# Will this change to a Trainium2 kernel pass its check?

The kernel runs 3 model parts in a row (switch, bloom560, glmedge) on the 8 cores of one Trainium2 chip. It is written with Tile and Bass and kept as a source tree under src/, which a build step joins into one file. The check builds it, runs it in the instruction-level simulator with the race detector on, and compares the outputs with a reference. The source before the change passes.

## The change

~~~diff
--- a/src/bloom560/attention.py
+++ b/src/bloom560/attention.py
@@ -9,7 +9,7 @@
 SUM = (64, 127)
 class Phase:
     def __init__(self, k, x, t, projections):
-        self.k, self.x, self.t, self.projections = k, x, t, projections
+        self.k, self.x, self.t, self.projections, self.scored = k, x, t, projections, []
         self.h, self.c = PHASES[x]
         self.q, self.key = (k.a.qb2, k.a.kb2) if self.h else (k.a.qa2, k.a.ka2)
         self.tiles, self.keys = range(4 * self.c, 4 * self.c + 4), range(4 * self.c + 4)
@@ -27,8 +27,9 @@
         return s, self.k.a.bank(2 * (s % 2), 2)
     def score(self, i):
         k, a, nc = self.k, self.k.a, self.k.nc
-        if i == self.tiles[0]:
+        if not self.scored:
             self.wait_for(Q, K)
+        self.scored.append(i)
         n, (s, out) = 128 * i + 128, self.slot()
         for x in range(0, n, 512):
             last = nc.tensor.matmul(out[:, x : min(n, x + 512)], self.q[:, 128 * i : 128 * i + 128], self.key[:, x : min(n, x + 512)], start=True, stop=True)
@@ -98,11 +99,11 @@
         k.pe.wait(nc.scalar, k.pe(last))
         mix = a.mix2[64 * self.h : 64 * self.h + 64, :, 64 * self.c : 64 * self.c + 64].rearrange("p s (b j) -> p b s j", b=2)
         self.t["sent", self.x] = k.act(nc.scalar.copy(mix, turned.rearrange("p (b s j) -> p b s j", b=2, s=8)))
-def beside(one, two, steps={}, tail=()):
+def beside(one, two, steps={}, tail=(), ahead=None):
     todo = [] if two is None else list(two.keys)
     behind = None
     for i in range(4):
-        if one is not None:
+        if one is not None and one.tiles[i] not in one.scored:
             one.score(one.tiles[i])
         for _ in range(-(-len(todo) // (4 - i))):
             j = todo.pop(0)
@@ -114,6 +115,8 @@
             steps[i]()
     if one is not None:
         one.terms()
+    if ahead is not None:
+        ahead.score(ahead.tiles[0])
     if tail:
         tail[0]()
     if two is not None:
@@ -132,14 +135,14 @@
     one.project(Q)
     one.project(V)
     idle = lambda bank: (lambda: warm(k, bank, 1))
-    beside(phases[0], None, steps={0: idle(7), 1: idle(7), 2: idle(7), 3: one.turn})
+    beside(phases[0], None, steps={0: idle(7), 1: idle(7), 2: idle(7), 3: one.turn}, ahead=phases[1])
     def keys():
         two.project(K, one.ticks[K])
         k.pe.wait(k.nc.sync, k.pe.n)
         loads()
     beside(phases[1], phases[0], steps={i: idle(7) for i in range(4)}, tail=(keys, lambda: two.project(Q, one.ticks[V])))
     free = lambda: [(k.act, t["sent", 0])]
-    beside(phases[2], phases[1], steps={1: lambda: two.project(V, free()), 2: two.turn})
+    beside(phases[2], phases[1], steps={1: lambda: two.project(V, free()), 2: two.turn}, ahead=phases[3])
     beside(phases[3], phases[2])
     beside(None, phases[3])
 
--- a/src/bloom560/plan.py
+++ b/src/bloom560/plan.py
@@ -13,7 +13,7 @@
     ),
     **stack(A0 + 22_016, ("zall2_0", [8, 6, 64], BF), ("zall2_1", [8, 6, 64], BF), ("mix2", [8, 128], BF), ("got2", [8, 128], BF)),
     **stack(A0 + 22_016, ("hid2", [32, 128], BF), ("h3t", [8, 128], BF), ("z3", [1024], BF)),
-    **stack(A0 + 38_944, ("y1b", [1024], BF), ("brow2", [2, 1024], BF), end=A0 + 45_088),
+    **stack(A0 + 38_944, ("y1b_0", [512], BF), ("y1b_1", [512], BF), ("brow2", [2, 1024], BF), end=A0 + 45_088),
     **stack(
         A0 + 47_136,
         ("slope2", [2], BF), ("ga2", [6], BF), ("ba2", [6], BF), ("gx2", [6], BF), ("bx2", [6], BF), ("ga2f", [6], F32), ("gx2f", [6], F32),
--- a/src/bloom560/sections.py
+++ b/src/bloom560/sections.py
@@ -9,11 +9,10 @@
 def begin(k):
     with section(
         k, "bloom_norm",
-        pe="ps comb back_in ident z2 vrows wraw2 ba2 wext2 bx2 zeros",
+        pe="ps comb back_in ident z2 zeros",
         act="ps y0b mv2 z2t",
-        dve="y0b st2 mv2 z2 cols bias2 qa2 qb2 ka2 kb2 v2",
+        dve="y0b st2 mv2 z2 qa2 qb2 ka2 kb2 v2",
     ):
-        prepare.biases(k)
         warm(k, 6, 6)
         front.norm(k, *combine.combine(k))
         finished(k, k.dve, "z2t", "ps")
@@ -37,9 +36,9 @@
     nc = k.nc
     with section(
         k, "bloom_mlp",
-        pe="ps zeros ones brow2 ident y0b got2 wo2 z3 h3t hid2 y1b odd3h " + " ".join(f"wu2_{i} wd2_{i}" for i in range(8)),
-        act="ps mv2 shift2 z3 h3t gm2f bm2f hid2 cols y1b r3",
-        dve="st2 mv2 shift2 z3 h3t gm2f bm2f y1b junk3 r3 odd3 odd3r odd3h strip3 own3 g3 g3f w3u",
+        pe="ps zeros ones brow2 ident y0b got2 wo2 z3 h3t hid2 y1b_0 y1b_1 odd3h " + " ".join(f"wd2_{i}" for i in range(8)),
+        act="ps mv2 shift2 z3 h3t gm2f bm2f hid2 cols r3",
+        dve="st2 mv2 shift2 z3 h3t gm2f bm2f y1b_1 junk3 r3 odd3 odd3r odd3h strip3 own3 g3 g3f w3u",
     ):
         late = load.load_down(k, (6, 7))
         gain = glm_load.load_gain(k)
@@ -50,6 +49,7 @@
         ready = outproj.norm(k, ticks)
         glm_front.own_rows(k)
         gelu = mlp.up(k, ready)
+        finished(k, k.pe, *(f"wu2_{i}" for i in range(8)))
         k.pe.wait(nc.sync, k.pe.n)
         glm_load.load_down(k)
         nc.scalar.preload_act_table_set(LN_EXP)
--- a/src/common/exchange.py
+++ b/src/common/exchange.py
@@ -14,7 +14,7 @@
             work()
 def to_rank0(k, tile, every, place):
     tc = k.tc
-    with tc.collective(replica_groups=CORES, shared_outs=[every], sems=1, stream="outputs") as cc:
+    with tc.collective(replica_groups=CORES, shared_outs=[every], sems=1, stream=tile.display_name) as cc:
         for arm in tc.SwitchCoreId([mybir.EngineType.Pool], n=128):
             rank = arm.logical % 8
             if rank:
--- a/src/glmedge/front.py
+++ b/src/glmedge/front.py
@@ -1,5 +1,6 @@
 import concourse.bass as bass
 from src.common.kernel import ACTF, ALU
+from src.common.order import finished
 from src.common.norm import mean_square
 from src.bloom560.outproj import HALVES
 from src.glmedge.config import EPS, KT, R
@@ -15,14 +16,16 @@
     nc, a, pe, v, s, dve, act = k.nc, k.a, k.pe, k.nc.vector, k.nc.scalar, k.dve, k.act
     (lo, mid), (_, hi) = HALVES
     pe.wait(v, done[0])
-    one = dve(v.tensor_copy(a.y1b[:, lo:mid], a.ps[:, lo:mid]))
+    one = dve(v.tensor_copy(a.y1b_0[:], a.ps[:, lo:mid]))
+    finished(k, dve, "y1b_0")
     dve.wait(v, one)
-    dve(mean_square(nc, v, a.junk3[:], a.y1b[:, lo:mid], R, a.r3[:, 0:1]))
+    dve(mean_square(nc, v, a.junk3[:], a.y1b_0[:], R, a.r3[:, 0:1]))
     pe.wait(s, done[1])
-    two = act(s.copy(a.y1b[:, mid:hi], a.ps[:, mid:hi]))
+    two = act(s.copy(a.y1b_1[:], a.ps[:, mid:hi]))
+    finished(k, act, "y1b_1")
     act.wait(v, two)
     dve.wait(v, dve.n)
-    dve.wait(v, dve(mean_square(nc, v, a.junk3[:], a.y1b[:, mid:hi], R, a.r3[:, 1:2])))
+    dve.wait(v, dve(mean_square(nc, v, a.junk3[:], a.y1b_1[:], R, a.r3[:, 1:2])))
     dve.wait(s, dve(v.tensor_scalar(a.r3[:, 0:1], a.r3[:, 0:1], a.r3[:, 1:2], EPS, op0=ALU.add, op1=ALU.add)))
     act.wait(s, act(s.activation(a.r3[:, 0:1], a.r3[:, 0:1], ACTF.Ln)))
     return one, two, act(s.activation(a.r3[:, 0:1], a.r3[:, 0:1], ACTF.Exp, scale=-0.5))
@@ -35,8 +38,9 @@
     k.act.wait(nc.tensor, two)
     out = a.bank(2)
     for t in range(KT):
-        for term in range(2):
-            last = nc.tensor.matmul(out[:, 16 * t : 16 * t + 16], a.y1b[0:32, t::KT], a.odd3h[0:32, term, :], start=term == 0, stop=term == 1)
+        for rows, half in ((slice(0, 64), a.y1b_0), (slice(64, 128), a.y1b_1)):
+            for term in range(2):
+                last = nc.tensor.matmul(out[rows, 16 * t : 16 * t + 16], half[0:32, t::KT], a.odd3h[0:32, term, :], start=term == 0, stop=term == 1)
     pe.wait(v, pe(last))
     dve(v.tensor_copy(a.x4own[:], out[:, 0:128].rearrange("p (k j) -> p k j", k=KT)))
 
--- a/src/glmedge/mlp.py
+++ b/src/glmedge/mlp.py
@@ -38,7 +38,7 @@
 def down(k, hid):
     nc, a, pe = k.nc, k.a, k.pe
     for n in range(4):
-        last = nc.tensor.matmul(a.bank(BANKS[n]), a.own3[0:32, :], a.y1b[0:32, 512 * (n % 2) : 512 * (n % 2) + 512], start=True, stop=False)
+        last = nc.tensor.matmul(a.bank(BANKS[n]), a.own3[0:32, :], (a.y1b_0, a.y1b_1)[n % 2][0:32, :], start=True, stop=False)
     for n in range(4):
         for m in range(FT):
             k.dve.wait(nc.tensor, hid[m // 4])
--- a/src/glmedge/plan.py
+++ b/src/glmedge/plan.py
@@ -3,7 +3,7 @@
     **stack(WO2, ("w3g", [2, 8, 768], BF), ("w3u", [2, 8, 768], BF), end=A0 + 22_016),
     **stack(WU2, ("wd3", [6, 2048], BF)),
     **stack(A0 + 22_016, ("part3", [8, 256], BF), ("parts3", [8, 256], BF)),
-    **stack(WU2 + 24_576, ("y2all", [8, 256], BF), ("y1all", [8, 1024], BF)),
+    **stack(WU2 + 24_576, ("y2all", [8, 256], BF), ("y1all_0", [8, 512], BF), ("y1all_1", [8, 512], BF)),
     **stack(A0 + 30_208, ("hid3", [6, 128], BF), ("gate3", [768], F32), ("y2b", [256], BF), ("junk3", [512], BF), ("x4own", [8, 16], BF), end=A0 + 38_400),
     **stack(A0 + 45_088, ("x4", [8, 8, 16], BF)),
     **stack(
--- a/src/glmedge/sections.py
+++ b/src/glmedge/sections.py
@@ -4,7 +4,7 @@
 def feed(k):
     with section(
         k, "glm_mlp",
-        pe="ps w3g w3u x4 own3 y1b hid3 wd3 zeros",
+        pe="ps w3g w3u x4 own3 y1b_0 y1b_1 hid3 wd3 zeros",
         act="ps gate3 part3",
         dve="ps gate3 hid3 part3",
     ):
--- a/src/schedule.py
+++ b/src/schedule.py
@@ -20,9 +20,10 @@
         exchange(k, [(a.got2[:], a.mix2[:])], rearrange=HEADS)
         store_y0 = rows_to_rank0(k, a.y0b, None, k.outs[0])
         bloom.feed(k)
+        store_y1 = rows_to_rank0(k, a.y1b_0, a.y1all_0, k.outs[1][:, 0:512])
+        on_rank0(k, lambda: (store_y0(), store_y1()))
         exchange(k, [(a.x4[:], a.x4own[:])], repeat="R p k m -> S p R k m")
-        store_y1 = rows_to_rank0(k, a.y1b, a.y1all, k.outs[1])
-        on_rank0(k, lambda: (store_y0(), store_y1()))
+        on_rank0(k, rows_to_rank0(k, a.y1b_1, a.y1all_1, k.outs[1][:, 512:1024]))
         glm.feed(k)
         exchange(k, [(a.parts3[:], a.part3[:])], rearrange="R p S f -> S p R f")
         glm.finish(k)
--- a/src/switch/front.py
+++ b/src/switch/front.py
@@ -4,9 +4,11 @@
 from src.switch.config import D, EPS, KT
 ON_ACT = (1, 3, 4, 5, 7)
 def load_x(k, half):
-    x = k.ins["switch_x"][512 * half : 512 * half + 512, :].rearrange("(p i) f -> p i f", i=4)
-    ticket = k.stream.load(k.a.x1all, k.a.x1all[:, 4 * half : 4 * half + 4, :], x)
-    return {4 * half + i: ticket for i in range(4)}
+    x, got = k.ins["switch_x"][512 * half : 512 * half + 512, :].rearrange("(p i) f -> p i f", i=4), {}
+    for i in (0, 2):
+        ticket = k.stream.load(k.a.x1all, k.a.x1all[:, 4 * half + i : 4 * half + i + 2, :], x[:, i : i + 2, :])
+        got |= {4 * half + i: ticket, 4 * half + i + 1: ticket}
+    return got
 def turn(k, got, ready, i):
     nc, a, pe = k.nc, k.a, k.pe
     nc.tensor.wait_ge(*got[i])
--- a/src/switch/route.py
+++ b/src/switch/route.py
@@ -4,65 +4,44 @@
 from src.switch.config import SLOTS, WINDOW
 def load_gates(k):
     g, st, a = k.ins["switch_gates"], k.stream, k.a
-    tickets = [st.load(a.gall, a.gall[32 * b : 32 * b + 32, :, :], src(g, 2048 * b, (8, 32), (256, 8), (1, 8))) for b in range(4)]
-    return tickets, st.load(a.gown, a.gown[:], src(g, k.pid_s * 256, (2048, 4), (8, 32), (1, 8)))
-def masks(k, got):
-    a, v, dve = k.a, k.nc.vector, k.dve
-    for ticket in (*got[0], got[1]):
-        v.wait_ge(*ticket)
-    v.tensor_scalar(a.mown[:], a.gown[:], 0.0, None, op0=ALU.not_equal)
+    for b in range(4):
+        st.load(a.gall, a.gall[32 * b : 32 * b + 32, :, :], src(g, 2048 * b, (8, 32), (256, 8), (1, 8)))
+    st.load(a.gown, a.gown[:], src(g, k.pid_s * 256, (2048, 4), (8, 32), (1, 8)))
+def sender(k):
+    nc, a, v, dve, ps = k.nc, k.a, k.nc.vector, k.dve, k.a.bank(7)
+    v.tensor_copy(a.gownf[:], a.gown[:])
+    dve.wait(nc.tensor, dve(v.tensor_scalar(a.mown[:], a.gown[:], 0.0, None, op0=ALU.not_equal)))
+    k.pe.wait(v, k.pe(nc.tensor.matmul(ps[:, 0:8], a.below[:], a.mown[:], start=True, stop=True)))
+    dve.wait(v, dve(v.scalar_tensor_tensor(a.rank[:], ps[:, 0:8], 1.0, a.mown[:], op0=ALU.add, op1=ALU.mult)))
+    dve.wait(v, dve(v.tensor_scalar(a.rank[:], a.rank[:], -1.0, None, op0=ALU.add)))
+    wide = lambda x: x.unsqueeze(2).broadcast_to([128, 8, 16])
+    for h in range(2):
+        sel, pos = a.sel[:, h, :].rearrange("p (c j) -> p c j", c=8), a.pos16[:, h, :].unsqueeze(1).broadcast_to([128, 8, 16])
+        last = v.tensor_tensor(sel, wide(a.rank[:]), pos, op=ALU.is_equal)
+    dve.wait(v, dve(last))
+    for h in range(2):
+        sel, selg = (x[:, h, :].rearrange("p (c j) -> p c j", c=8) for x in (a.sel, a.selg))
+        last = v.tensor_tensor(selg, sel, wide(a.gown[:]), op=ALU.mult)
+    return dve(last)
+def receiver(k):
+    nc, a, v, dve, pe, ps = k.nc, k.a, k.nc.vector, k.dve, k.pe, k.a.bank(7)
     dve.wait(v, dve(v.tensor_scalar(a.mall[:], a.gall[:], 0.0, None, op0=ALU.not_equal)))
     dve.wait(v, dve(v.tensor_copy(a.mine[:], a.mall[:, :, bass.ds(k.pid, 1)].rearrange("p r c -> p (r c)"))))
-    return dve(v.tensor_copy(a.mexp[:], a.mine[:].unsqueeze(2).broadcast_to([128, 8, 16])))
-def count(k, masked, free):
-    nc, a, ps = k.nc, k.a, k.a.bank(6)
-    k.dve.wait(nc.tensor, masked)
-    k.act.wait(nc.tensor, free)
-    nc.tensor.matmul(ps[:, 0:8], a.below[:], a.mown[:], start=True, stop=True)
+    dve.wait(nc.tensor, dve(v.tensor_copy(a.mexp[:], a.mine[:].unsqueeze(2).broadcast_to([128, 8, 16]))))
     nc.tensor.matmul(ps[:, 16:17], a.mexp[:].rearrange("p d j -> p (d j)"), a.ones[:, 0:1], start=True, stop=True)
-    return k.pe(nc.tensor.matmul(ps[0:1, 64:128], a.ones[:, 0:1], a.mall[:].rearrange("p r c -> p (r c)"), start=True, stop=True))
-def read_counts(k, counted):
-    a, v, dve, ps = k.a, k.nc.vector, k.dve, k.a.bank(6)
-    k.pe.wait(v, counted)
-    rank = dve(v.scalar_tensor_tensor(a.rank[:], ps[:, 0:8], 1.0, a.mown[:], op0=ALU.add, op1=ALU.mult))
+    pe.wait(v, pe(nc.tensor.matmul(ps[0:1, 64:128], a.ones[:, 0:1], a.mall[:].rearrange("p r c -> p (r c)"), start=True, stop=True)))
     v.tensor_copy(a.nrow[:, 0:1], ps[:, 16:17])
-    v.tensor_copy(a.nrowb[:, 0:1], ps[:, 16:17])
-    dve.wait(v, rank)
-    v.tensor_scalar(a.rank[:], a.rank[:], -1.0, None, op0=ALU.add)
-    return dve(v.tensor_copy(a.cnt[0:1, :], ps[0:1, 64:128]))
-def starts(k, read):
-    nc, a, v = k.nc, k.a, k.nc.vector
-    k.dve.wait(nc.tensor, read)
-    k.pe.wait(v, k.pe(nc.tensor.matmul(a.bank(6)[:, 17:18], a.blocks[:], a.nrowb[:, 0:1], start=True, stop=True)))
-    return k.dve(v.tensor_copy(a.nrow[:, 1:2], a.bank(6)[:, 17:18]))
-def sender(k, read):
-    a, g = k.a, k.nc.gpsimd
-    k.dve.wait(g, read)
-    k.pool.wait(g, k.pool(g.tensor_copy(a.gownf[:], a.gown[:])))
-    for c in range(8):
-        cols, rank = slice(16 * c, 16 * c + 16), a.rank[:, c : c + 1]
-        g.tensor_scalar(a.sel[:, :, cols], a.pos16[:], rank, None, op0=ALU.is_equal)
-        last = g.tensor_scalar(a.selg[:, :, cols], a.pos16[:], rank, a.gownf[:, c : c + 1], op0=ALU.is_equal, op1=ALU.mult)
-    k.pool(last)
-def receiver(k, started):
-    a, g, pool = k.a, k.nc.gpsimd, k.pool
-    k.dve.wait(g, started)
-    g.tensor_scalar(a.val[:, 0, :], a.row16[:], a.nrow[:, 0:1], None, op0=ALU.is_lt)
-    pool.wait(g, pool(g.tensor_scalar(a.val[:, 1, :], a.row16[:], a.nrow[:, 1:2], 1.0, op0=ALU.add, op1=ALU.add)))
-    pool.wait(g, pool(g.tensor_tensor(a.val[:, 0, :], a.val[:, 0, :], a.val[:, 1, :], op=ALU.mult)))
-    pool.wait(g, pool(g.tensor_scalar(a.val[:, 0, :], a.val[:, 0, :], -1.0, None, op0=ALU.add)))
-    g.tensor_scalar(a.compact[:, 0, :], a.count[:], a.val[:, 0, 0:1], None, op0=ALU.is_equal)
-    pool(g.tensor_scalar(a.compact[:, 1, :], a.count[:], a.val[:, 0, 1:2], None, op0=ALU.is_equal))
-def turn(k):
-    nc, a, v = k.nc, k.a, k.nc.vector
-    bank = a.bank(7, dtype=BF)
-    for h in range(2):
-        nc.tensor.transpose(bank[:, 128 * h : 128 * h + 128], a.selg[:, h, :], a.ident[:])
-        for s in range(2):
-            last = nc.tensor.transpose(bank[:, 256 + 256 * s + 128 * h : 384 + 256 * s + 128 * h], a.compact[:, h, 128 * s : 128 * s + 128], a.ident[:])
-    k.pe.wait(v, k.pe(last))
-    v.tensor_copy(a.comb[:].rearrange("p h t -> p (h t)"), bank[:, 0:256])
-    k.dve(v.tensor_copy(a.expand[:].rearrange("p s h t -> p (s h t)"), bank[:, 256:768]))
+    v.tensor_copy(a.cnt[0:1, :], ps[0:1, 64:128])
+    dve.wait(nc.tensor, dve(v.tensor_copy(a.nrowb[:, 0:1], ps[:, 16:17])))
+    pe.wait(v, pe(nc.tensor.matmul(ps[:, 17:18], a.blocks[:], a.nrowb[:, 0:1], start=True, stop=True)))
+    overflow(k)
+    dve.wait(v, dve(v.tensor_copy(a.nrow[:, 1:2], ps[:, 17:18])))
+    v.tensor_scalar(a.val[:, 0, :], a.row16[:], a.nrow[:, 0:1], None, op0=ALU.is_lt)
+    dve.wait(v, dve(v.tensor_scalar(a.val[:, 1, :], a.row16[:], a.nrow[:, 1:2], 1.0, op0=ALU.add, op1=ALU.add)))
+    dve.wait(v, dve(v.tensor_tensor(a.val[:, 0, :], a.val[:, 0, :], a.val[:, 1, :], op=ALU.mult)))
+    dve.wait(v, dve(v.tensor_scalar(a.val[:, 0, :], a.val[:, 0, :], -1.0, None, op0=ALU.add)))
+    v.tensor_scalar(a.compact[:, 0, :], a.count[:], a.val[:, 0, 0:1], None, op0=ALU.is_equal)
+    return dve(v.tensor_scalar(a.compact[:, 1, :], a.count[:], a.val[:, 0, 1:2], None, op0=ALU.is_equal))
 def overflow(k):
     a, v, dve = k.a, k.nc.vector, k.dve
     one = lambda i: a.ncmax[0:1, i : i + 1]
@@ -73,4 +52,15 @@
     dve.wait(v, dve(v.tensor_scalar(one(9), one(9), float(WINDOW), None, op0=ALU.is_gt)))
     dve.wait(v, dve(v.tensor_tensor(one(10), one(8), one(9), op=ALU.max)))
     dve(v.tensor_copy(a.flag[0:1, 0:1], one(10)))
+def turn(k, ready):
+    nc, a, v = k.nc, k.a, k.nc.vector
+    bank = a.bank(7, dtype=BF)
+    k.dve.wait(nc.tensor, ready)
+    for h in range(2):
+        nc.tensor.transpose(bank[:, 128 * h : 128 * h + 128], a.selg[:, h, :], a.ident[:])
+        for s in range(2):
+            last = nc.tensor.transpose(bank[:, 256 + 256 * s + 128 * h : 384 + 256 * s + 128 * h], a.compact[:, h, 128 * s : 128 * s + 128], a.ident[:])
+    k.pe.wait(v, k.pe(last))
+    v.tensor_copy(a.comb[:].rearrange("p h t -> p (h t)"), bank[:, 0:256])
+    k.dve(v.tensor_copy(a.expand[:].rearrange("p s h t -> p (s h t)"), bank[:, 256:768]))
 
--- a/src/switch/sections.py
+++ b/src/switch/sections.py
@@ -2,18 +2,17 @@
 from src.bloom560 import prepare
 from src.common import columns, constants
 from src.common.norm import LN_EXP
-from src.common.order import section
+from src.common.order import finished, section
 from src.common.warm import warm
 from src.switch import attention, experts, front, load, outproj, qkv, route
 def attend(k):
     nc, a = k.nc, k.a
     with section(
         k, "switch_attention",
-        pe="ps ident x1all h1t r1h r1l w_qkv mown mexp mall ones below blocks nrowb qa1 qb1 k1 p1 pt1 v1 nat1 flip",
+        pe="ps ident zeros x1all h1t r1h r1l w_qkv qa1 qb1 k1 p1 pt1 v1 nat1 flip",
         act="ps x1all junk_s r1 rb1 h1t w_qkv w_raw ga1f v1 s1 negm1 p1 pt1",
-        dve="ps ga1 gm1 ga1f gm1f x1all junk_v r1 rb1 h1t w_qkv w_raw k1 qa1 qb1 gown gall mown mall mine mexp rank nrow nrowb cnt row16 "
-        "counti bias_a bias_b s1 negm1 pt1 rec1 nat1 mix1",
-        pool=constants.ALL + " gx2 bx2 wext2 r1 r1h r1l v1 mix1 qa1 qb1 rank sel pos16 selg gown gownf row16 nrow val compact count",
+        dve="ps ga1 gm1 ga1f gm1f x1all junk_v r1 rb1 h1t w_qkv w_raw k1 qa1 qb1 row16 counti bias_a bias_b s1 negm1 pt1 rec1 nat1 mix1",
+        pool=constants.ALL + " gx2 bx2 wext2 r1 r1h r1l v1 mix1 qa1 qb1",
     ):
         nc.scalar.preload_act_table_set(LN_EXP)
         early, late = constants.build(k)
@@ -27,7 +26,8 @@
         got_x |= front.load_x(k, 1)
         got_w |= qkv.load_w(k, (2,))
         k.find_index()
-        got_g, got_b = route.load_gates(k), load.load_bias(k)
+        route.load_gates(k)
+        got_b = load.load_bias(k)
         got_m = columns.direct(k, a.gm1, "switch_g_m", 6)
         load.load_out_projection(k)
         load.load_own_tokens(k)
@@ -38,54 +38,54 @@
         bloom_load.load_out_projection(k)
         bloom_load.load_up(k, range(2))
         k.pool.wait(nc.tensor, early)
+        warm(k, 0, 4)
         ready, last = {}, {}
         for i in range(4):
             front.turn(k, got_x, ready, i)
             front.square(k, got_x, i, last)
-        rb0, r0 = front.rstd(k, 0, last)
         nc.vector.wait_ge(*got_c)
         gain = k.dve(nc.vector.tensor_copy(a.ga1f[:], a.ga1[:]))
         folded = qkv.fold_gain(k, got_w, gain, (0, 1))
+        squared = dict(last)
         for i in range(4, 8):
             front.turn(k, got_x, ready, i)
+            if i == 4:
+                rb0, r0 = front.rstd(k, 0, squared)
             front.square(k, got_x, i, last)
         k.pool.wait(nc.vector, zeros)
         qkv.project_qk(k, 0, ready, folded, rb0)
         rb1, r1 = front.rstd(k, 1, last)
         folded_v = qkv.fold_gain(k, got_w, gain, (2,))
         qkv.project_qk(k, 1, ready, folded, rb1)
-        qkv.query_b(k)
-        constants.build_rows(k, late)
-        masked = route.masks(k, got_g)
+        queries = qkv.query_b(k)
+        v0 = qkv.project_v(k, 0, folded_v, r0, ones, ready[6])
+        v1 = qkv.project_v(k, 1, folded_v, r1, ones, ready[7])
+        ready = [(k.dve, queries), (k.act, v1), (k.pool, late)]
+        attention.attention(k, {"ready": ready, "zeros": zeros, "bias": got_b})
         nc.vector.wait_ge(*got_m)
         k.dve(nc.vector.tensor_copy(a.gm1f[:], a.gm1[:]))
-        v0 = qkv.project_v(k, 0, folded_v, r0, ones, ready[6])
-        v1 = qkv.project_v(k, 1, folded_v, r1, ones, ready[7])
-        read = route.read_counts(k, route.count(k, masked, v0))
-        started = route.starts(k, read)
-        route.sender(k, read)
-        route.receiver(k, started)
-        ready = [(k.dve, read), (k.act, v1), (k.pool, late)]
-        attention.attention(k, {"ready": ready, "zeros": zeros, "bias": got_b})
+        constants.build_rows(k, late)
 def dispatch(k):
     a = k.a
     with section(
         k, "switch_dispatch",
-        pe="ps ident selg compact xo got1 wo1 sel h1 rhl zeros",
-        act="ps junk_s rr sent",
-        dve="ps comb expand ncmax cnt flag h1 rr rhl sent",
+        pe="ps ident selg compact xo got1 wo1 sel h1 rhl zeros below mown mexp ones mall blocks nrowb",
+        act="ps junk_s rr",
+        dve="ps gown gownf mown rank sel pos16 selg gall mall mine mexp nrow nrowb cnt ncmax flag row16 val compact count comb expand h1 rr rhl",
     ):
-        route.turn(k)
-        route.overflow(k)
-        warm(k, 6, 12)
+        route.sender(k)
+        warm(k, 6, 8)
         outproj.select(k, outproj.project(k))
+        finished(k, k.act, "sent")
+        finished(k, k.dve, "sent")
+        route.turn(k, route.receiver(k))
 def expert(k):
     nc, a = k.nc, k.a
     with section(
         k, "switch_experts",
-        pe="ps sent_in compact hc w_e_gate w_e_up hid1 w_e_down expand eo zeros",
-        act="ps gm1f hc relu1 eo back wraw2 ga2f wqkv2",
-        dve="ps gm1f hc relu1 hid1 eo back alibi2 slope2 slr2 counti ga2 gx2 gm2 bm2 ga2f gx2f gm2f bm2f wqkv2 wext2",
+        pe="ps sent_in compact hc w_e_gate w_e_up hid1 w_e_down expand eo zeros ident vrows wraw2 ba2 wext2 bx2",
+        act="ps gm1f hc relu1 eo wraw2 ga2f wqkv2",
+        dve="ps cols bias2 gm1f hc relu1 hid1 eo alibi2 slope2 slr2 counti ga2 gx2 gm2 bm2 ga2f gx2f gm2f bm2f wqkv2 wext2",
         pool="hid1 alibi2 counti",
     ):
         tail = k.pool(nc.gpsimd.memset(a.hid1[:, :, experts.SLOTS :], 0.0))
@@ -100,4 +100,7 @@
         for _ in aside:
             pass
         experts.expand(k, hid, experts.down(k, hid, tail))
+        finished(k, k.act, "back")
+        finished(k, k.dve, "back")
+        prepare.biases(k)
 
~~~

## Review

No result has been printed yet. The diff moves routing into dispatch, splits y1b, adds finished marks and reorders stores. It adds finished in three files and edits section lists in the three sections.py files. What do section and finished in order.py do with the tiles that are named to them?

~~~text
$ cat -n src/common/order.py | sed -n '1,32p'
1	from contextlib import contextmanager
2	class Counter:
3	    def __init__(self, tc, name, engine):
4	        self.sem, self.engine, self.n = tc.alloc_semaphore(name), engine, 0
5	        self.seen = {}
6	    def __call__(self, ins, by=1):
7	        ins.then_inc(self.sem, by)
8	        self.n += by
9	        return self.n
10	    def wait(self, engine, tick):
11	        if tick > self.seen.get(engine, 0):
12	            engine.wait_ge(self.sem, tick)
13	            self.seen[engine] = tick
14	    def reset(self):
15	        self.n, self.seen = 0, {}
16	def finished(k, counter, *names):
17	    k.early.setdefault((counter.sem, counter.n), []).extend(getattr(k.a, x)[:] for x in names)
18	@contextmanager
19	def section(k, name, **uses):
20	    counters = dict(pe=k.pe, act=k.act, dve=k.dve, pool=k.pool)
21	    for c in counters.values():
22	        c.reset()
23	    k.stream.reset()
24	    k.early, done = {}, {}
25	    with k.tc.tile_critical(name=name, done=done):
26	        yield
27	        for which, names in uses.items():
28	            c = counters[which]
29	            assert c.n, (name, which)
30	            done.setdefault((c.sem, c.n), []).extend(getattr(k.a, x)[:] for x in names.split())
31	        for key, tensors in (*k.early.items(), *k.stream.done.items()):
32	            done.setdefault(key, []).extend(tensors)
~~~

In order.py section stores each list under the counter value at the section's end, and finished under the value at its own place. The diff changes the stream argument in to_rank0 of exchange.py. How do exchange, to_rank0 and rows_to_rank0 choose streams, semaphores and shared outputs?

~~~text
$ cat -n src/common/exchange.py | sed -n '1,46p'
1	from concourse import mybir
2	from concourse.replica_groups import get_cc_xor_peer_info
3	from src.common.arena import BF
4	from src.common.kernel import CORES
5	def exchange(k, parts, **pattern):
6	    with k.tc.collective(replica_groups=CORES, shared_outs=[out for out, _ in parts], sems=len(parts) + 1) as cc:
7	        for (out, in_), sem in zip(parts, cc.sems):
8	            inc = cc.remote_dma_broadcast_einops(out, in_, remote_sem=sem, local_sem=cc.sems[-1], **pattern)
9	            cc.wait_inc(sem, inc, acquire=[out])
10	            cc.wait_inc(cc.sems[-1], k.nc.gpsimd.remote_dma_broadcast_local_sem_inc, acquire_for_writing=[in_], block_collective=True)
11	def on_rank0(k, work):
12	    for arm in k.tc.SwitchCoreId([mybir.EngineType.SP], n=128):
13	        if arm.logical % 8 == 0:
14	            work()
15	def to_rank0(k, tile, every, place):
16	    tc = k.tc
17	    with tc.collective(replica_groups=CORES, shared_outs=[every], sems=1, stream="outputs") as cc:
18	        for arm in tc.SwitchCoreId([mybir.EngineType.Pool], n=128):
19	            rank = arm.logical % 8
20	            if rank:
21	                peer = get_cc_xor_peer_info(arm.logical, rank, node_id_4=arm.node_id_4)
22	                route = dict(pid=peer.peer_pid, routing_id=peer.peer_routing_id, dma_engine_mask=peer.peer_dma_mask)
23	                cc.remote_dma(place(rank), tile[:], remote_sem=cc.sems[0], **route)
24	                continue
25	            cc.wait_entry_barrier(synchronizes=[])
26	            masks = [get_cc_xor_peer_info(arm.logical ^ r, r, node_id_4=arm.node_id_4).peer_dma_mask for r in range(1, 8)]
27	            cc.wait_inc(cc.sems[0], sum(mask.bit_count() for mask in masks), acquire=[every])
28	def rows_to_rank0(k, tile, every, out):
29	    sync, n = k.nc.sync, tile.shape[1]
30	    through_hbm = every is None
31	    every = k.nc.dram_tensor(f"{tile.display_name}_all", [8, 128, n], BF) if through_hbm else every
32	    rows = out[:, :].rearrange("(b r j) f -> b j r f", b=4, r=8)
33	    sync.dma_start(out=rows[:, :, 0, :], in_=tile[:])
34	    def store():
35	        for b in range(4):
36	            part = every[1:, 32 * b : 32 * b + 32, :].rearrange("r j f -> j r f") if through_hbm else every[32 * b : 32 * b + 32, 1:, :]
37	            sync.dma_start(out=rows[b, :, 1:, :], in_=part)
38	    to_rank0(k, tile, every[:, :, :], (lambda rank: every[rank, :, :]) if through_hbm else (lambda rank: every[:, rank, :]))
39	    return store
40	def columns_to_rank0(k, tile, every, out):
41	    n = tile.shape[1]
42	    def store():
43	        k.nc.sync.dma_start(out=out[:, 0:n], in_=tile[:])
44	        k.nc.sync.dma_start(out=out[:, n:], in_=every[:, 1:, :].rearrange("p r f -> p (r f)"))
45	    to_rank0(k, tile, every[:], lambda rank: every[:, rank, :])
46	    on_rank0(k, store)
~~~

Exchanges take no stream name and the stores all pass the name outputs, which the diff replaces by the tile's display name. The rank-0 branch waits for the barrier. The diff also moves routing into dispatch. Does switch/outproj.py wait for the new sel writes, and which banks does it use?

~~~text
$ cat -n src/switch/outproj.py | sed -n '1,47p'
1	from src.common.arena import BF
2	from src.common.kernel import ACTF, ALU
3	from src.common.norm import mean_square
4	from src.switch.config import D, EPS
5	WIDE = ((0, 512), (512, 768))
6	def project(k):
7	    nc, a = k.nc, k.a
8	    ticks = []
9	    for lo, hi in WIDE:
10	        nc.tensor.matmul(a.ps[:, lo:hi], a.ident[:], a.xo[:, lo:hi], start=True, stop=False)
11	    for lo, hi in WIDE:
12	        for r in range(8):
13	            last = nc.tensor.matmul(a.ps[:, lo:hi], a.got1[:, r, :], a.wo1[:, r, lo:hi], start=False, stop=r == 7)
14	        ticks.append(k.pe(last))
15	    return ticks
16	def select(k, ticks):
17	    nc, a, pe, act, dve = k.nc, k.a, k.pe, k.act, k.dve
18	    v, s = nc.vector, nc.scalar
19	    pe.wait(s, ticks[0])
20	    squared = act(mean_square(nc, s, a.junk_s[:, 0:512], a.ps[:, 0:512], D, a.rr[:, 0:1]))
21	    act.wait(v, squared)
22	    cast = [dve(v.tensor_copy(a.h1[:, 0:512], a.ps[:, 0:512]))]
23	    pe.wait(v, ticks[1])
24	    cast.append(dve(v.tensor_copy(a.h1[:, 512:D], a.ps[:, 512:D])))
25	    dve.wait(s, cast[1])
26	    act.wait(v, act(mean_square(nc, s, a.junk_s[:, 512:D], a.ps[:, 512:D], D, a.rr[:, 1:2])))
27	    dve.wait(s, dve(v.tensor_scalar(a.rr[:, 0:1], a.rr[:, 0:1], a.rr[:, 1:2], EPS, op0=ALU.add, op1=ALU.add)))
28	    act.wait(s, act(s.activation(a.rr[:, 0:1], a.rr[:, 0:1], ACTF.Ln)))
29	    rstd = act(s.activation(a.rr[:, 0:1], a.rr[:, 0:1], ACTF.Exp, scale=-0.5))
30	    for (lo, hi), tick in zip(WIDE, cast):
31	        dve.wait(nc.tensor, tick)
32	        for h in range(2):
33	            last = nc.tensor.matmul(a.ps[:, 1024 * (h + 1) + lo : 1024 * (h + 1) + hi], a.sel[:, h, :], a.h1[:, lo:hi], start=True, stop=True)
34	    pe(last)
35	    act.wait(v, rstd)
36	    dve.wait(v, dve(v.tensor_copy(a.rhl[:, 0:1], a.rr[:, 0:1])))
37	    dve.wait(nc.tensor, dve(v.tensor_tensor(a.rhl[:, 1:2], a.rr[:, 0:1], a.rhl[:, 0:1], op=ALU.subtract)))
38	    for h in range(2):
39	        last = nc.tensor.matmul(a.bank(6)[:, 2 * h : 2 * h + 2], a.sel[:, h, :], a.rhl[:], start=True, stop=True)
40	    pe.wait(v, pe(last))
41	    dve.wait(v, dve(v.tensor_copy(a.rr[:, 2:6], a.bank(6)[:, 0:4])))
42	    terms = a.rr[:, 2:6].rearrange("p (h t) -> p h t", t=2)
43	    scaled = dve(v.tensor_tensor(a.rr[:, 6:8], terms[:, :, 0], terms[:, :, 1], op=ALU.add))
44	    for eng, c, h in ((s, act, 0), (v, dve, 1)):
45	        dve.wait(eng, scaled)
46	        rows, scale = a.ps[:, 1024 * (h + 1) : 1024 * (h + 1) + D], a.rr[:, 6 + h : 7 + h]
47	        c(s.activation(a.sent[:, h, :], rows, ACTF.Copy, scale=scale) if eng is s else v.tensor_scalar_mul(a.sent[:, h, :], rows, scale))
~~~

Outproj.py uses banks 0 to 6, and line 31 makes PE wait for cast[0], a DVE tick taken after sender's sel writes, so sel is ordered. Bank 7 stays apart. How do slot, score and terms in bloom560/attention.py guard the banks that an early score would take?

~~~text
$ cat -n src/bloom560/attention.py | sed -n '1,78p'
1	from src.bloom560.qkv import K, Q, TURNED, V, Projection
2	from src.common.arena import BF
3	from src.common.kernel import ACTF, ALU
4	from src.common.warm import warm
5	PHASES = ((0, 0), (1, 0), (0, 1), (1, 1))
6	SLOTS = 4
7	ALL = (slice(0, 128), slice(2, 130))
8	OWN = (slice(0, 64), slice(63, 127))
9	SUM = (64, 127)
10	class Phase:
11	    def __init__(self, k, x, t, projections):
12	        self.k, self.x, self.t, self.projections = k, x, t, projections
13	        self.h, self.c = PHASES[x]
14	        self.q, self.key = (k.a.qb2, k.a.kb2) if self.h else (k.a.qa2, k.a.ka2)
15	        self.tiles, self.keys = range(4 * self.c, 4 * self.c + 4), range(4 * self.c + 4)
16	    def wait_for(self, *what):
17	        for projection in self.projections[: self.c + 1]:
18	            for m in what:
19	                for counter, tick in projection.ticks[m]:
20	                    counter.wait(self.k.nc.tensor, tick)
21	    def slot(self):
22	        s = self.t["s1"]
23	        self.t["s1"] += 1
24	        if ("read", s - 2) in self.t:
25	            counter, tick = self.t["read", s - 2]
26	            counter.wait(self.k.nc.tensor, tick)
27	        return s, self.k.a.bank(2 * (s % 2), 2)
28	    def score(self, i):
29	        k, a, nc = self.k, self.k.a, self.k.nc
30	        if i == self.tiles[0]:
31	            self.wait_for(Q, K)
32	        n, (s, out) = 128 * i + 128, self.slot()
33	        for x in range(0, n, 512):
34	            last = nc.tensor.matmul(out[:, x : min(n, x + 512)], self.q[:, 128 * i : 128 * i + 128], self.key[:, x : min(n, x + 512)], start=True, stop=True)
35	        k.pe.wait(nc.vector, k.pe(last))
36	        self.t["read", s] = k.dve, k.dve(nc.vector.tensor_tensor_reduce(
37	            out=out[:, 0:n], in0=out[:, 0:n], in1=a.alibi2[:, self.h, 1024 - n : 1024], scale=-1.0, scalar=3.0e38,
38	            op0=ALU.add, op1=ALU.min, accum_out=a.negm2[:, self.h, i : i + 1],
39	        ))
40	    def terms(self):
41	        a, v, h, dve = self.k.a, self.k.nc.vector, self.h, self.k.dve
42	        own = slice(self.tiles[0], self.tiles[-1] + 1)
43	        dve.wait(v, dve.n)
44	        dve.wait(v, dve(v.tensor_tensor(a.negm2[:, h, own], a.negm2[:, h, own], a.slr2[:, h, own], op=ALU.subtract)))
45	        dve.wait(v, dve(v.tensor_copy(a.cc2[:, h, own, 0], a.negm2[:, h, own])))
46	        self.t["terms", self.x] = dve(v.tensor_tensor(a.cc2[:, h, own, 1], a.negm2[:, h, own], a.cc2[:, h, own, 0], op=ALU.subtract))
47	    def rows(self):
48	        k, a, nc = self.k, self.k.a, self.k.nc
49	        k.dve.wait(nc.tensor, self.t["terms", self.x])
50	        s, out = self.slot()
51	        for i in self.tiles:
52	            last = nc.tensor.matmul(out[0:2, 128 * (i % 4) : 128 * (i % 4) + 128], a.cc2[:, self.h, i, :], a.ident[:], start=True, stop=True)
53	        k.pe.wait(nc.scalar, k.pe(last))
54	        at = 0 if self.h else 64
55	        tick = k.act(nc.scalar.copy(self.q[at : at + 2, 512 * self.c : 512 * self.c + 512], out[0:2, 0:512]))
56	        self.t["read", s] = k.act, tick
57	        self.t["rows", self.x] = tick
58	    def weigh(self, j):
59	        k, a, nc, t, c = self.k, self.k.a, self.k.nc, self.t, self.c
60	        s = t["s2"]
61	        t["s2"] += 1
62	        lo = max(128 * j, 512 * c)
63	        n = 512 * c + 512 - lo
64	        if j == 0:
65	            self.wait_for(TURNED)
66	            k.act.wait(nc.tensor, t["rows", self.x])
67	        if s >= 2:
68	            k.act.wait(nc.tensor, t["exp", s - 2])
69	        out, diagonal = a.bank(4 + s % 2)[:, 0:n], 128 * j >= 512 * c
70	        last = nc.tensor.matmul(out, self.key[:, 128 * j : 128 * j + 128], self.q[:, lo : lo + n], start=True, stop=not diagonal)
71	        if diagonal:
72	            last = nc.tensor.matmul(out[:, 0:128], a.ident[:], a.future[:], start=False, stop=True)
73	        k.pe.wait(nc.scalar, k.pe(last))
74	        if s >= SLOTS:
75	            k.pe.wait(nc.scalar, t["mix", s - SLOTS])
76	        t["exp", s] = k.act(nc.scalar.activation(a.pt2[:, s % SLOTS, 0:n], out, ACTF.Exp, bias=a.slr2[:, self.h, j : j + 1]))
77	        self.t[self.x, j] = s
78	    def mix(self, j):
~~~

Attention.py shows score guarded by the read of slot s - 2, and c is 0 in phases 0 and 1, so n is at most 512 and each score there lies in bank 0 or bank 2. The early scores, of phases 1 and 3, read qb2 and kb2, while rows of phases 0 and 2 writes qa2. Which banks and tiles do biases and alongside use?

~~~text
$ cat -n src/bloom560/prepare.py | sed -n '1,63p'
1	from src.bloom560.config import BIG, KIN
2	from src.common import columns
3	from src.common.arena import BF
4	from src.common.kernel import ACTF, ALU
5	def zero(k):
6	    a, g = k.a, k.nc.gpsimd
7	    for tile in (a.gx2, a.bx2):
8	        g.memset(tile[:], 0.0)
9	    return k.pool(g.memset(a.wext2[:, :, 4:6, :], 0.0))
10	def pad(k):
11	    a, v = k.a, k.nc.vector
12	    for tile, rows in ((a.qa2, slice(64, 128)), (a.qb2, slice(0, 64)), (a.ka2, slice(64, 128)), (a.kb2, slice(0, 64))):
13	        tick = k.dve(v.memset(tile[rows, :], 0.0))
14	    k.dve.wait(v, tick)
15	    v.memset(a.ka2[64:66, :], 1.0)
16	    v.memset(a.kb2[0:2, :], 1.0)
17	    k.dve(v.memset(a.v2[:, :, 64::65], 1.0))
18	def alongside(k):
19	    a, g, v, s, pool, dve, act = k.a, k.nc.gpsimd, k.nc.vector, k.nc.scalar, k.pool, k.dve, k.act
20	    ints = a.alibi2[:, 1, :].bitcast(a.counti.dtype)
21	    pool.wait(v, pool(g.iota(ints, pattern=[[1, 1024]], base=-896, channel_multiplier=-1)))
22	    dve.wait(v, dve(v.tensor_scalar_mul(a.alibi2[:, 0, :], ints, a.slope2[:, 0:1])))
23	    yield
24	    scaled = dve(v.tensor_scalar_mul(a.alibi2[:, 1, :], ints, a.slope2[:, 1:2]))
25	    pool.wait(v, pool(g.iota(a.counti[:, 0:8], pattern=[[128, 8]], base=0, channel_multiplier=1)))
26	    for h in range(2):
27	        v.tensor_scalar_mul(a.slr2[:, h, :], a.counti[:, 0:8], a.slope2[:, h : h + 1])
28	    yield
29	    dve.wait(g, scaled)
30	    for h in range(2):
31	        out = a.alibi2[:, h, :]
32	        last = g.affine_select(out=out, in_=out, pattern=[[-1, 1024]], compare_op=ALU.is_ge, fill=-BIG, base=896, channel_multiplier=1)
33	    pool(last)
34	    for f, b in ((a.ga2f, a.ga2), (a.gx2f, a.gx2), (a.gm2f, a.gm2)):
35	        v.tensor_copy(f[:], b[:])
36	    cast = dve(v.tensor_copy(a.bm2f[:], a.bm2[:]))
37	    dve.wait(s, cast)
38	    dve.wait(v, cast)
39	    scaled = None
40	    for t in range(KIN + 1):
41	        if scaled is not None:
42	            act.wait(v, scaled)
43	            out = a.wqkv2[0:43, t - 1, :, :]
44	            dve(v.scalar_tensor_tensor(out, a.wext2[0:43, :, t - 1, :], a.gx2f[0:43, t - 1 : t], out, op0=ALU.mult, op1=ALU.add))
45	        if t < KIN:
46	            scaled = act(s.activation(a.wqkv2[:, t, :, :], a.wraw2[:, :, t, :], ACTF.Copy, scale=a.ga2f[:, t : t + 1]))
47	        yield
48	def biases(k):
49	    nc, a, v, pe, dve = k.nc, k.a, k.nc.vector, k.pe, k.dve
50	    pe.wait(v, pe(columns.turn(k, a.bank(7))))
51	    cols = dve(v.tensor_copy(a.cols[:], a.bank(7).bitcast(BF)[:, 0 : columns.NT]))
52	    dve.wait(nc.tensor, cols)
53	    for m in range(3):
54	        out = a.bank(7)[:, m : m + 1]
55	        for t in range(KIN):
56	            nc.tensor.matmul(out, a.wraw2[:, m, t, :], a.ba2[:, t : t + 1], start=t == 0, stop=False)
57	        for t in range(KIN):
58	            last = nc.tensor.matmul(out, a.wext2[0:43, m, t, :], a.bx2[0:43, t : t + 1], start=False, stop=t == KIN - 1)
59	    pe.wait(v, pe(last))
60	    dve.wait(v, cols)
61	    at = columns.AT["bloom560_b_q"]
62	    dve.wait(v, dve(v.tensor_tensor(a.bias2[:, 0:3], a.bank(7)[:, 0:3], a.cols[:, at : at + 3], op=ALU.add)))
63	    dve(v.tensor_scalar(a.bias2[:, 3:4], a.bias2[:, 0:1], 0.125, None, op0=ALU.mult))
~~~

Prepare.py shows biases writing bank 7 twice through columns.turn and matmuls, with no wait of its own ahead of the first write. That guard now falls to experts. Which banks do gate_up, down and expand use, and who still reads bank 7 there?

~~~text
$ cat -n src/switch/experts.py | sed -n '1,69p'
1	from src.common.kernel import ACTF, ALU, chain
2	from src.switch.config import FT, KT, SLOTS
3	from src.switch.outproj import WIDE
4	def compaction(k):
5	    nc, a, pe = k.nc, k.a, k.pe
6	    ticks = []
7	    for bank, tiles in ((2, (0, 1)), (3, (2, 3)), (4, (4,)), (7, (5,))):
8	        outs = {t: a.bank(bank)[:, 256 * (t % 2) : 256 * (t % 2) + SLOTS] for t in tiles}
9	        for t in tiles:
10	            last = chain(nc, outs[t], ((a.sent_in[:, h, t::KT], a.compact[:, h, 0:SLOTS]) for h in range(2)))
11	        on_act = bank in (2, 4)
12	        eng, c = (nc.scalar, k.act) if on_act else (nc.vector, k.dve)
13	        pe.wait(eng, pe(last))
14	        for t in tiles:
15	            scale = a.gm1f[:, t : t + 1]
16	            ins = nc.scalar.activation(a.hc[:, t, :], outs[t], ACTF.Copy, scale=scale) if on_act else nc.vector.tensor_scalar_mul(a.hc[:, t, :], outs[t], scale)
17	            ticks.append((c, c(ins)))
18	    return ticks
19	def gate_up(k, ready, aside):
20	    nc, a, pe, dve, v, s = k.nc, k.a, k.pe, k.dve, k.nc.vector, k.nc.scalar
21	    ticks = []
22	    for c, tick in ready:
23	        c.wait(nc.tensor, tick)
24	    for m in range(FT):
25	        out, cols = a.bank((5, 6, 4, 7)[m % 4]), slice(128 * m, 128 * m + 128)
26	        if m >= 4:
27	            dve.wait(nc.tensor, ticks[m - 4])
28	        chain(nc, out[:, 0:SLOTS], ((a.w_e_gate[:, t, cols], a.hc[:, t, :]) for t in range(KT)))
29	        tick = pe(chain(nc, out[:, 256 : 256 + SLOTS], ((a.w_e_up[:, t, cols], a.hc[:, t, :]) for t in range(KT))))
30	        pe.wait(s, tick)
31	        if m >= 2:
32	            dve.wait(s, ticks[m - 2])
33	        k.act.wait(v, k.act(s.activation(a.relu1[:, m % 2, :], out[:, 0:SLOTS], ACTF.Relu)))
34	        ticks.append(dve(v.tensor_tensor(a.hid1[:, m, 0:SLOTS], a.relu1[:, m % 2, :], out[:, 256 : 256 + SLOTS], op=ALU.mult)))
35	        next(aside, None)
36	    return ticks
37	def down(k, hid, zeros):
38	    nc, a, pe = k.nc, k.a, k.pe
39	    k.pool.wait(nc.tensor, zeros)
40	    done = []
41	    for (lo, hi), low, high in zip(WIDE, (2, 3), (4, 7)):
42	        first, second = a.bank(low)[:, 0 : hi - lo], a.bank(high)[:, 0 : hi - lo]
43	        for m in range(FT):
44	            k.dve.wait(nc.tensor, hid[m])
45	            last = nc.tensor.matmul(first, a.hid1[:, m, 0:128], a.w_e_down[:, m, lo:hi], start=m == 0, stop=m == FT - 1)
46	        pe.wait(nc.scalar, pe(last))
47	        done.append((k.act, k.act(nc.scalar.copy(a.eo[:, 0, lo:hi], first))))
48	        for m in range(FT):
49	            part = second[64 * (m % 2) : 64 * (m % 2) + 64, :]
50	            last = nc.tensor.matmul(part, a.hid1[:, m, 128:192], a.w_e_down[:, m, lo:hi], start=m < 2, stop=m >= FT - 2)
51	        pe.wait(nc.vector, pe(last))
52	        done.append((k.dve, k.dve(nc.vector.tensor_copy(a.eo[:, 1, lo:hi], second))))
53	    return done
54	def expand(k, hid, done):
55	    nc, a, pe, dve = k.nc, k.a, k.pe, k.dve
56	    dve.wait(nc.tensor, hid[FT - 1])
57	    for (lo, hi), ready, banks in zip(WIDE, (done[:2], done[2:]), ((5, 6), (3, 3))):
58	        for c, tick in ready:
59	            c.wait(nc.tensor, tick)
60	        for h in range(2):
61	            out = a.bank(banks[h])[:, (hi - lo) * h * (lo > 0) : (hi - lo) * (h * (lo > 0) + 1)]
62	            last = chain(nc, out, ((a.expand[:, s, h, :], a.eo[:, s, lo:hi]) for s in range(2)))
63	            if lo == 0:
64	                eng, c, copy = (nc.vector, dve, nc.vector.tensor_copy) if h else (nc.scalar, k.act, nc.scalar.copy)
65	                pe.wait(eng, pe(last))
66	                c(copy(a.back[:, h, lo:hi], out))
67	        if lo:
68	            pe.wait(nc.scalar, pe(last))
69	            k.act(nc.scalar.copy(a.back[:, :, lo:hi], a.bank(3).rearrange("p (h f) -> p h f", h=2)))
~~~

Experts.py closes the bank 7 question: line 52 copies it on DVE, and lines 58 and 59 make PE wait for done[2:] before biases can follow. The y1b halves remain open. What does feed in bloom560/sections.py do before and after mlp.up?

~~~text
$ cat -n src/bloom560/sections.py | sed -n '1,61p'
1	from src.bloom560 import attention, front, load, mlp, outproj, prepare
2	from src.common.norm import LN_EXP
3	from src.common.order import finished, section
4	from src.common.warm import warm
5	from src.glmedge import front as glm_front
6	from src.glmedge import load as glm_load
7	from src.glmedge import mlp as glm_mlp
8	from src.switch import combine
9	def begin(k):
10	    with section(
11	        k, "bloom_norm",
12	        pe="ps comb back_in ident z2 vrows wraw2 ba2 wext2 bx2 zeros",
13	        act="ps y0b mv2 z2t",
14	        dve="y0b st2 mv2 z2 cols bias2 qa2 qb2 ka2 kb2 v2",
15	    ):
16	        prepare.biases(k)
17	        warm(k, 6, 6)
18	        front.norm(k, *combine.combine(k))
19	        finished(k, k.dve, "z2t", "ps")
20	        prepare.pad(k)
21	def attend(k):
22	    with section(
23	        k, "bloom_attention",
24	        pe="ps ident wqkv2 zall2_0 zall2_1 vt2 qa2 qb2 ka2 kb2 cc2 future pt2 v2 nat2 zeros",
25	        act="ps bias2 qa2 ka2 qb2 vt2 v2 slr2 pt2 mix2",
26	        dve="ps bias2 qb2 kb2 alibi2 negm2 slr2 cc2 rec2 nat2",
27	        pool="strip3 odd3",
28	    ):
29	        glm_front.constants(k)
30	        def loads():
31	            load.load_up(k, (2, 7))
32	            load.load_row_biases(k)
33	            load.load_down(k, range(2, 6))
34	        warm(k, 3, 16)
35	        attention.attention(k, loads)
36	def feed(k):
37	    nc = k.nc
38	    with section(
39	        k, "bloom_mlp",
40	        pe="ps zeros ones brow2 ident y0b got2 wo2 z3 h3t hid2 y1b odd3h " + " ".join(f"wu2_{i} wd2_{i}" for i in range(8)),
41	        act="ps mv2 shift2 z3 h3t gm2f bm2f hid2 cols y1b r3",
42	        dve="st2 mv2 shift2 z3 h3t gm2f bm2f y1b junk3 r3 odd3 odd3r odd3h strip3 own3 g3 g3f w3u",
43	    ):
44	        late = load.load_down(k, (6, 7))
45	        gain = glm_load.load_gain(k)
46	        warm(k, 2, 12)
47	        ticks = outproj.project(k)
48	        k.pe.wait(nc.sync, ticks[1])
49	        loaded = glm_load.load_gate_up(k) | {"g": gain}
50	        ready = outproj.norm(k, ticks)
51	        glm_front.own_rows(k)
52	        gelu = mlp.up(k, ready)
53	        k.pe.wait(nc.sync, k.pe.n)
54	        glm_load.load_down(k)
55	        nc.scalar.preload_act_table_set(LN_EXP)
56	        glm_mlp.fold(k, loaded, "gate", range(8))
57	        glm_mlp.fold(k, loaded, "up", range(4))
58	        done = mlp.down(k, gelu, late)
59	        glm_front.turn(k, *glm_front.round_rows(k, done))
60	        finished(k, k.dve, "x4own", "ps", "w3g")
61	        glm_mlp.fold(k, loaded, "up", range(4, 8))
~~~

Feed places x4own's finish after turn, and begin starts with biases, whose line 52 wait in prepare.py made PE follow DVE before warm. In experts the moved biases still read bank 7 once on DVE after their last matmul, at line 62. Which banks does combine write first, and does PE wait for DVE before that?

~~~text
$ cat -n src/switch/combine.py | sed -n '1,12p'
1	from src.switch.outproj import WIDE
2	def combine(k):
3	    nc, a, pe = k.nc, k.a, k.pe
4	    ticks = []
5	    for lo, hi in WIDE:
6	        for h in range(2):
7	            last = nc.tensor.matmul(a.ps[:, lo:hi], a.comb[:, h, :], a.back_in[:, h, lo:hi], start=False, stop=h == 1, skip_group_check=True)
8	        ticks.append(pe(last))
9	    pe.wait(nc.vector, ticks[0])
10	    first = k.dve(nc.vector.tensor_copy(a.y0b[:, 0:512], a.ps[:, 0:512]))
11	    pe.wait(nc.scalar, ticks[1])
12	    return (k.dve, first), (k.act, k.act(nc.scalar.copy(a.y0b[:, 512:768], a.ps[:, 512:768])))
~~~

Combine.py adds onto banks 0 and 1 with start=False, and its DVE cast gives first, so bank 7 is not written there. PE's wait for DVE ahead of any bank 7 write stays open. Which banks does bloom560/front.py use and after which waits?

~~~text
$ cat -n src/bloom560/front.py | sed -n '1,22p'
1	from src.bloom560.config import EPS, KIN
2	from src.common.arena import BF
3	from src.common.kernel import ACTF, ALU
4	def norm(k, first, rest):
5	    nc, a, v, s, dve, act = k.nc, k.a, k.nc.vector, k.nc.scalar, k.dve, k.act
6	    first[0].wait(v, first[1])
7	    one = dve(v.bn_stats(out=a.st2[:, 0, :], in_=a.y0b[:, 0:256]))
8	    rest[0].wait(v, rest[1])
9	    v.bn_stats(out=a.st2[:, 1, :], in_=a.y0b[:, 256:768])
10	    dve.wait(v, one)
11	    dve.wait(v, dve(v.tensor_copy(a.st2[:, 2, :], a.st2[:, 0, :])))
12	    dve.wait(s, dve(v.bn_aggr(out=a.mv2[:], in_=a.st2[:, 0:3, :])))
13	    act.wait(s, act(s.activation(a.mv2[:, 1:2], a.mv2[:, 1:2], ACTF.Ln, bias=EPS)))
14	    act.wait(v, act(s.activation(a.mv2[:, 1:2], a.mv2[:, 1:2], ACTF.Exp, scale=-0.5)))
15	    dve.wait(nc.tensor, dve(v.tensor_scalar(a.z2[:], a.y0b[:], a.mv2[:, 0:1], a.mv2[:, 1:2], op0=ALU.subtract, op1=ALU.mult)))
16	    for i, (eng, counter, copy) in enumerate(((s, act, s.copy), (v, dve, v.tensor_copy))):
17	        zt = a.bank(2 + i, dtype=BF)[:, 0:384]
18	        for t in range(3):
19	            last = nc.tensor.transpose(zt[:, 128 * t : 128 * t + 128], a.z2[:, 3 * i + t :: KIN], a.ident[:])
20	        k.pe.wait(eng, k.pe(last))
21	        out = a.z2t[:, :, 3 * i : 3 * i + 3, :].rearrange("p c k j -> p k c j")
22	        counter(copy(out, zt.rearrange("p (k c j) -> p k c j", k=3, c=2)))
~~~

Front.py writes banks 2 and 3 after line 15 makes PE wait for DVE, so bloom_norm leaves bank 7 alone. The bytes of bias2, y1b and wu2_3 to wu2_5 remain open. Where do the sources place and use bias2, y1b, y1all, wu2 and HALVES?

~~~text
$ grep -rnE 'HALVES =|bias2|wu2|y1b|y1all|WU2 = |A0 = |\btwo\)|, one\)|"(zall2_0|hid2|z2|z2t|wraw2|vt2)"' src
src/bloom560/sections.py:14:        dve="y0b st2 mv2 z2 cols bias2 qa2 qb2 ka2 kb2 v2",
src/bloom560/sections.py:19:        finished(k, k.dve, "z2t", "ps")
src/bloom560/sections.py:25:        act="ps bias2 qa2 ka2 qb2 vt2 v2 slr2 pt2 mix2",
src/bloom560/sections.py:26:        dve="ps bias2 qb2 kb2 alibi2 negm2 slr2 cc2 rec2 nat2",
src/bloom560/sections.py:40:        pe="ps zeros ones brow2 ident y0b got2 wo2 z3 h3t hid2 y1b odd3h " + " ".join(f"wu2_{i} wd2_{i}" for i in range(8)),
src/bloom560/sections.py:41:        act="ps mv2 shift2 z3 h3t gm2f bm2f hid2 cols y1b r3",
src/bloom560/sections.py:42:        dve="st2 mv2 shift2 z3 h3t gm2f bm2f y1b junk3 r3 odd3 odd3r odd3h strip3 own3 g3 g3f w3u",
src/bloom560/mlp.py:16:                w = getattr(a, f"wu2_{t}")
src/bloom560/front.py:10:    dve.wait(v, one)
src/bloom560/plan.py:4:    **{f"wu2_{c}": (WU2 + 8192 * c, [4096], BF) for c in range(8)},
src/bloom560/plan.py:6:    **stack(WQ2, ("wraw2", [3, 6, 128], BF), ("wqkv2", [6, 3, 128], BF), end=A0),
src/bloom560/plan.py:11:        ("y0b", [768], BF), ("z2", [768], BF), ("z2t", [2, 6, 64], BF), ("qa2", [1024], BF), ("ka2", [1024], BF), ("qb2", [1024], BF), ("kb2", [1024], BF),
src/bloom560/plan.py:12:        ("vt2", [1024], BF), ("v2", [8, 130], BF), ("pt2", [4, 512], BF), ("nat2", [4, 64], BF), end=A0 + 22_016,
src/bloom560/plan.py:14:    **stack(A0 + 22_016, ("zall2_0", [8, 6, 64], BF), ("zall2_1", [8, 6, 64], BF), ("mix2", [8, 128], BF), ("got2", [8, 128], BF)),
src/bloom560/plan.py:15:    **stack(A0 + 22_016, ("hid2", [32, 128], BF), ("h3t", [8, 128], BF), ("z3", [1024], BF)),
src/bloom560/plan.py:16:    **stack(A0 + 38_944, ("y1b", [1024], BF), ("brow2", [2, 1024], BF), end=A0 + 45_088),
src/bloom560/plan.py:21:        ("cc2", [2, 8, 2], BF), ("rec2", [8], F32), ("bias2", [4], F32), ("st2", [4, 6], F32), ("mv2", [2], F32), ("shift2", [1], F32), end=A0 + 48_160,
src/bloom560/outproj.py:4:HALVES = ((0, 512), (512, 1024))
src/bloom560/attention.py:130:    phases = [Phase(k, x, t, (one, two)) for x in range(4)]
src/bloom560/prepare.py:62:    dve.wait(v, dve(v.tensor_tensor(a.bias2[:, 0:3], a.bank(7)[:, 0:3], a.cols[:, at : at + 3], op=ALU.add)))
src/bloom560/prepare.py:63:    dve(v.tensor_scalar(a.bias2[:, 3:4], a.bias2[:, 0:1], 0.125, None, op0=ALU.mult))
src/bloom560/load.py:28:        tile = getattr(k.a, f"wu2_{c}")
src/bloom560/qkv.py:16:            self.ticks[V] = [(k.act, k.act(s.activation(a.vt2[:, cols], bank, ACTF.Identity, bias=a.bias2[:, 2:3])))]
src/bloom560/qkv.py:19:        tile_a, tile_b, scale, bias_a = (a.ka2, a.kb2, 1.0, a.bias2[:, 1:2]) if m == K else (a.qa2, a.qb2, 0.125, a.bias2[:, 3:4])
src/bloom560/qkv.py:21:        two = k.dve(v.tensor_scalar(tile_b[head_b, cols], bank[head_b, :], a.bias2[head_b, m : m + 1], scale, op0=ALU.add, op1=ALU.mult))
src/bloom560/qkv.py:22:        self.ticks[m] = [(k.act, one), (k.dve, two)]
src/schedule.py:24:        store_y1 = rows_to_rank0(k, a.y1b, a.y1all, k.outs[1])
src/common/arena.py:7:A0 = 158_208
src/glmedge/sections.py:7:        pe="ps w3g w3u x4 own3 y1b hid3 wd3 zeros",
src/glmedge/mlp.py:41:        last = nc.tensor.matmul(a.bank(BANKS[n]), a.own3[0:32, :], a.y1b[0:32, 512 * (n % 2) : 512 * (n % 2) + 512], start=True, stop=False)
src/glmedge/front.py:18:    one = dve(v.tensor_copy(a.y1b[:, lo:mid], a.ps[:, lo:mid]))
src/glmedge/front.py:19:    dve.wait(v, one)
src/glmedge/front.py:20:    dve(mean_square(nc, v, a.junk3[:], a.y1b[:, lo:mid], R, a.r3[:, 0:1]))
src/glmedge/front.py:22:    two = act(s.copy(a.y1b[:, mid:hi], a.ps[:, mid:hi]))
src/glmedge/front.py:23:    act.wait(v, two)
src/glmedge/front.py:25:    dve.wait(v, dve(mean_square(nc, v, a.junk3[:], a.y1b[:, mid:hi], R, a.r3[:, 1:2])))
src/glmedge/front.py:35:    k.act.wait(nc.tensor, two)
src/glmedge/front.py:39:            last = nc.tensor.matmul(out[:, 16 * t : 16 * t + 16], a.y1b[0:32, t::KT], a.odd3h[0:32, term, :], start=term == 0, stop=term == 1)
src/glmedge/plan.py:6:    **stack(WU2 + 24_576, ("y2all", [8, 256], BF), ("y1all", [8, 1024], BF)),
~~~

Plan.py places wu2_c at WU2 + 8192 * c, so y1all_0 from WU2 + 24_576 + 4096 meets wu2_3 and wu2_4, while bias2 lies below A0 + 48_160 and HALVES splits at 512. Does the last matmul tick of mlp.up cover every read of wu2?

~~~text
$ cat -n src/bloom560/mlp.py | sed -n '1,35p'
1	from src.bloom560.config import FT, KT
2	from src.bloom560.outproj import HALVES, row_bias
3	from src.common.columns import turned
4	from src.common.kernel import ACTF
5	def up(k, ready):
6	    nc, a, pe, act, s = k.nc, k.a, k.pe, k.act, k.nc.scalar
7	    ticks = []
8	    for g in range(FT // 4):
9	        bank = a.bank(3 + g % 4)
10	        if g >= 4:
11	            act.wait(nc.tensor, ticks[g - 4])
12	        for m in range(4 * g, 4 * g + 4):
13	            for t in range(KT):
14	                if g == 0:
15	                    ready[t][0].wait(nc.tensor, ready[t][1])
16	                w = getattr(a, f"wu2_{t}")
17	                last = nc.tensor.matmul(bank[:, 128 * (m % 4) : 128 * (m % 4) + 128], w[:, 128 * m : 128 * m + 128], a.h3t[:, t, :], start=t == 0, stop=t == KT - 1)
18	        pe.wait(s, pe(last))
19	        for m in range(4 * g, 4 * g + 4):
20	            last = s.activation(a.hid2[:, m, :], bank[:, 128 * (m % 4) : 128 * (m % 4) + 128], ACTF.Gelu_apprx_tanh, bias=turned(a, "bloom560_b_up", m))
21	        ticks.append(act(last))
22	    return ticks
23	def down(k, ticks, late):
24	    nc, a = k.nc, k.a
25	    done = []
26	    for lo, hi in HALVES:
27	        row_bias(k, 1, lo)
28	        for m in range(FT):
29	            k.act.wait(nc.tensor, ticks[m // 4])
30	            if lo == 0 and m % 4 == 0 and m // 4 in late:
31	                nc.tensor.wait_ge(*late[m // 4])
32	            w = getattr(a, f"wd2_{m // 4}")
33	            last = nc.tensor.matmul(a.ps[:, lo:hi], a.hid2[:, m, :], w[:, m % 4, lo:hi], start=False, stop=m == FT - 1, skip_group_check=True)
34	        done.append(k.pe(last))
35	    return done
~~~

Line 18 of mlp.py counts the last matmul of each group, so the tick after up follows each wu2 read there. The switch attention code and the meaning of done stay unread.

## Verdict

1. Routing moves into dispatch on DVE, biases into experts, y1b splits, stores get own streams, and two Bloom scores come early.
2. sel: sections ordered it before. Now outproj.py line 31 makes PE wait for cast[0], a DVE tick behind sender's writes. Outproj uses banks 0 to 6; sender uses bank 7. Experts' PE reads compact, listed under dispatch's final DVE count, behind turn's bank 7 copies.
3. Biases weigh most, on bank 7. experts.py lines 58 and 59 wait for the copy of line 52. Afterwards bloom_norm uses banks 0 to 3 and 6, and front.py line 15 makes PE follow DVE. Combine's sums in banks 0 and 1 survive.
4. Early scores: slot waits for the read of s - 2; phases 0 and 1 use banks 0 and 2 for scores; rows of phases 0 and 2 writes qa2, while the early scores read qb2 and kb2.
5. y1all_0 spans WU2 + 28_672 to WU2 + 36_864, over wu2_3 and wu2_4; the finish after mlp.up follows their reads. The halves split at 512, matching HALVES.
6. Each new stream is used once. The meaning of done for y1b_0, read by DVE after its finish, remains open; DMA only reads that tile, so a clean result is likely.

Forecast: passes.

## The check

~~~text
tile_stack_switch_bloom560_glmedge.py: 39 modules, 1580 lines
Relative error of output 0 in the simulator: 4.050e-03
Relative error of output 1 in the simulator: 6.750e-03
Relative error of output 2 in the simulator: 8.001e-03
1 passed
~~~

## What the pass rests on

The run confirmed the answer: the changed kernel passed with errors below 1 percent. The wait for ready in route.turn is the sole listed guard in the diff between receiver and the transposes. Which lines of the changed tree write or read compact and wait for ready?

~~~text
$ grep -rnE 'compact\[|"compact"|wait\(nc\.tensor, ready\)|route\.(turn|receiver|sender)' src
src/switch/experts.py:10:            last = chain(nc, outs[t], ((a.sent_in[:, h, t::KT], a.compact[:, h, 0:SLOTS]) for h in range(2)))
src/switch/sections.py:76:        route.sender(k)
src/switch/sections.py:81:        route.turn(k, route.receiver(k))
src/switch/route.py:43:    v.tensor_scalar(a.compact[:, 0, :], a.count[:], a.val[:, 0, 0:1], None, op0=ALU.is_equal)
src/switch/route.py:44:    return dve(v.tensor_scalar(a.compact[:, 1, :], a.count[:], a.val[:, 0, 1:2], None, op0=ALU.is_equal))
src/switch/route.py:58:    k.dve.wait(nc.tensor, ready)
src/switch/route.py:62:            last = nc.tensor.transpose(bank[:, 256 + 256 * s + 128 * h : 384 + 256 * s + 128 * h], a.compact[:, h, 128 * s : 128 * s + 128], a.ident[:])
src/switch/plan.py:16:        ("sel", [2, 128], BF), ("comb", [2, 128], BF), ("compact", [2, 256], BF), ("expand", [2, 2, 128], BF),
~~~

Route.py lines 43 and 44 write compact on DVE, line 58 holds the wait for ready, and line 62 transposes compact on PE in the same section. The patch takes line 58 away. Does the check stop on a read of compact before it is written?

The wait at route.py line 58 makes PE follow the DVE tick of receiver, which closes its writes of compact at lines 43 and 44. Both now stand in one section, so no section edge orders them. The last earlier PE wait on DVE is for nrowb; overflow, the second column of nrow, val and compact come on DVE after the matmul behind it. Without line 58 the transposes of line 62 would start right after that matmul, and PE should read compact while its bytes are still unwritten.

~~~diff
--- a/src/switch/route.py
+++ b/src/switch/route.py
@@ -55,7 +55,6 @@
 def turn(k, ready):
     nc, a, v = k.nc, k.a, k.nc.vector
     bank = a.bank(7, dtype=BF)
-    k.dve.wait(nc.tensor, ready)
     for h in range(2):
         nc.tensor.transpose(bank[:, 128 * h : 128 * h + 128], a.selg[:, h, :], a.ident[:])
         for s in range(2):
~~~

Bad read: the check likely reports an uninitialized read of compact by a PE transpose in switch_dispatch; a race report on compact or on bank 7 is the less likely outcome.

~~~text
tile_stack_switch_bloom560_glmedge.py: 39 modules, 1579 lines
E   concourse.bass_interp.WorkerRaceCondition: Worker process crashed during simulation: 1 (exit code 1), 2 (exit code 1), 3 (exit code 1), 4 (exit code 1), 5 (exit code 1), 6 (exit code 1), 7 (exit code 1), 8 (exit code 1)
E   Worker 1 raised bass_rust.PsumBankConflict: PSUM bank conflict (core 0): DVE READ(ps) and the earlier PE WRITE(ps) both use PSUM bank 7, partitions 0-31, and nothing orders them: the earlier instruction is PE instruction #410 and engine DVE is only synchronized with PE instructions through #404. Two engines may not access one 2048-byte PSUM bank within the same 32-partition quadrant at the same time, reads included and whether or not their bytes overlap (here partitions 0-127 on PE and 0-127 on DVE): the bank is one single-ported RAM per partition and the hardware does not arbitrate. On trn2 the NEFF runs to completion and NRT reports TRAINIUM_NC_ERROR_TYPE_PSUM_COLLISION (NRT_EXEC_COMPLETED_WITH_ERR, code 1004), a colliding read can return corrupted data and a colliding Activation or DVE write is mostly dropped; measured for every pairing of a PE write, an Activation read or write and a DVE read or write in one block, clean across quadrants and across banks. Order the two with a semaphore wait, or put them on different banks. (neuron-cc's scheduler fences such pairs, in a pass c
E   Prior Instruction I-1248 :  PE Matmult out=[dt.bfloat16@ps_set+7808:[[8192, 128], [1, 128]]] in=[dt.bfloat16@timed_kernel/ident_100_set:[[128, 128], [1, 128]], dt.bfloat16@timed_kernel/compact_131_set+384:[[512, 128], [1, 128]]] start_tensor_calc=True stop_tensor_calc=True is_transpose=True tile_size=(128, 128) tile_position=(0, 0)  update:S[pe]++1 layer=timed_kernel
E   Current Instruction I-1232 : DVE TensorCopy out=[dt.float32@timed_kernel/nrow_164_set+1:[[2, 128], [1, 1]]] in=[dt.float32@ps_set+3601:[[4096, 128], [1, 1]]]  update:S[dve]++1 layer=timed_kernel
E   Prior WRITE AP: PhysicalAccessPattern(ap=[[8192, 128], [1, 128]], offset=7808, dtype=dt.bfloat16, dynamic_ap_info=None, memref='ps', memsetref='ps_set', shape_register=None, bass_ap=None)
E   Current READ AP: PhysicalAccessPattern(ap=[[4096, 128], [1, 1]], offset=3601, dtype=dt.float32, dynamic_ap_info=None, memref='ps', memsetref='ps_set', shape_register=None, bass_ap=None)
E   Prior Instruction Traceback:
E     File "test_sim_stack_switch_bloom560_glmedge.py", line 1161, in test_tile_stack_switch_bloom560_glmedge
E       _rtest()
E     File "test_sim_stack_switch_bloom560_glmedge.py", line 867, in test_tile_stack_switch_bloom560_glmedge
E       _ret = tile_stack_switch_bloom560_glmedge_kernel(tc, ins, outs)
E     File "src/main.py:29, in tile_stack_switch_bloom560_glmedge_kernel
E       schedule__run(k)
E     File "src/schedule.py:12, in schedule__run
E       switch_sections__dispatch(k)
E     File "src/switch/sections.py:81, in switch_sections__dispatch
E       switch_route__turn(k, switch_route__receiver(k))
E     File "src/switch/route.py:61, in switch_route__turn
E       last = nc.tensor.transpose(bank[:, 256 + 256 * s + 128 * h : 384 + 256 * s + 128 * h], a.compact[:, h, 128 * s : 128 * s + 128], a.ident[:])
E   Current Instruction Traceback:
E     File "test_sim_stack_switch_bloom560_glmedge.py", line 1161, in test_tile_stack_switch_bloom560_glmedge
E       _rtest()
E     File "test_sim_stack_switch_bloom560_glmedge.py", line 867, in test_tile_stack_switch_bloom560_glmedge
E       _ret = tile_stack_switch_bloom560_glmedge_kernel(tc, ins, outs)
E     File "src/main.py:29, in tile_stack_switch_bloom560_glmedge_kernel
E       schedule__run(k)
E     File "src/schedule.py:12, in schedule__run
E       switch_sections__dispatch(k)
E     File "src/switch/sections.py:81, in switch_sections__dispatch
E       switch_route__turn(k, switch_route__receiver(k))
E     File "src/switch/route.py:38, in switch_route__receiver
E       dve.wait(v, dve(v.tensor_copy(a.nrow[:, 1:2], ps[:, 17:18])))
E   (The other workers' errors are in this exception's `raised`, and on stderr.)
1 failed
~~~

## Why

Receiver and turn of src/switch/route.py share PSUM bank 7 within switch_dispatch. In the changed kernel, line 58 makes PE wait for the DVE tick of line 44, which follows the bank 7 read of line 38. With line 58 the check passed; without it worker 1 raised PsumBankConflict on bank 7 between a PE transpose of compact and the nrow copy of line 38. The runs isolate neither a read of unwritten compact bytes nor the rest of the change.

The second forecast put an uninitialized read of compact first; it listed the second column of nrow among the DVE work but not as a read of bank 7, which the transposes write.

Transposes into bank 7 with no wait for line 38's DVE read failed; with line 58 they held, as did the earlier source, whose count reads lay in bank 6.

Read before the verdict: src/common/order.py:1-32, src/common/exchange.py:1-46, src/switch/outproj.py:1-47, src/bloom560/attention.py:1-78, src/bloom560/prepare.py:1-63, src/switch/experts.py:1-69, src/bloom560/sections.py:1-61, src/switch/combine.py:1-12, src/bloom560/front.py:1-22, src/bloom560/mlp.py:1-35.
